# Will this change to a Trainium2 kernel pass its check?

The kernel runs 3 model parts in a row (pe, gru, lumina) on the 8 cores of one Trainium2 chip. It is written with Tile and Bass and kept as a source tree under src/, which a build step joins into one file. The check builds it, runs it in the instruction-level simulator with the race detector on, and compares the outputs with a reference. The source before the change passes.

## The change

~~~diff
--- a/src/common/vectors.py
+++ b/src/common/vectors.py
@@ -33,7 +33,7 @@
     flat = ap[:, :].flatten() if len(ap.shape) == 2 else ap[:]
     return flat.rearrange("(r p) -> r p", p=P)
 def load_early(k, batch):
-    sb, ins, engine = k.sb, k.ins, k.nc.scalar
+    sb, ins, engine = k.sb, k.ins, k.nc.gpsimd
     batch.load(engine, sb.v_ga[:, :], ins["pe_g_a"][:].rearrange("(p c) -> p c", c=8))
     batch.load(engine, sb.v_ba[:, :], ins["pe_b_a"][:].rearrange("(p c) -> p c", c=8))
     for i, name in enumerate(("pe_b_q", "pe_b_k", "pe_b_v")):
--- a/src/pe/attention.py
+++ b/src/pe/attention.py
@@ -5,7 +5,7 @@
 BANKS_MAX, BANKS_SCORE, BANKS_OUT, BANKS_EARLY = banks.of("max")[::2], banks.of("score"), banks.of("out"), banks.of("tile")
 JOBS = [(j, h) for j in range(len(CHUNKS)) for h in range(2)]
 LEAD = 1
-EARLY = 2
+EARLY = 1
 LATER = (1, 3)
 class State:
     def __init__(self, k):
@@ -89,9 +89,9 @@
     maxes = s.maxes
     units = [unit for job in JOBS for unit in units_of(job)]
     later = {}
-    for _ in range(5):
+    for call in p.beside:
         maxes.pop(0)()
-    p.rest()
+        call()
     for _ in range(LEAD):
         maxes.pop(0)()
     for i in range(len(units) + 2 + LATER[-1]):
@@ -101,7 +101,7 @@
             maxes.pop(0)()
         if 2 <= i < len(units) + 2:
             job, t, tiles = units[i - 2]
-            k.pe.after(k.dve, p.values[2] if t + tiles > 8 else None)
+            k.pe.after(k.dve, p.values[min((t + tiles - 1) // 4, 2)])
             value(k, s, job, t, tiles)
             if t + tiles == TILES:
                 later[i + LATER[0]] = lambda job=job: invert(k, s, job)
--- a/src/pe/first.py
+++ b/src/pe/first.py
@@ -1,12 +1,14 @@
-from src.common import banks, rope, tables
+from src.common import banks, rope
+from src.common.warm import warm
 from src.pe import attention, norm, project
 from src.pe.config import CHUNKS, TILES, by_block
 IDLE = {0: 10, 1: 3, 2: 3, 3: 3}
-def blank(k):
-    nc, sb = k.nc, k.sb
-    k.pool.chain(nc.gpsimd.memset(sb.pe_va[:, :, 64:192], 1.0))
-    k.pool.chain(nc.gpsimd.memset(sb.pe_qa[64:128, :, :], 0.0))
-    return k.pool.chain(nc.gpsimd.memset(sb.pe_ka[64:128, :, :], 1.0))
+def blank(k, i):
+    sb, j, h = k.sb, i // 2 % 2, i % 2
+    cols = slice(640 * j, 640 * j + 640)
+    part, value = ((sb.pe_qa[64:128, h, cols], 0.0), (sb.pe_ka[64:128, h, cols], 1.0), (sb.pe_va[:, 5 * h : 5 * h + 5, 64:192], 1.0))[i // 4]
+    k.pool.after(k.pool, k.pool.n)
+    return k.pool.chain(k.nc.gpsimd.memset(part, value))
 class First:
     def __init__(self, k, loads):
         self.k, self.loads, self.n, self.p = k, loads, norm.Norm(), project.Chunks()
@@ -15,6 +17,7 @@
         for t in tiles:
             norm.stats(self.k, self.n, t, self.loads.x[t])
             norm.rows(self.k, self.n, t)
+            self.p.blank = blank(self.k, t)
     def scale(self, t):
         norm.scale(self.k, self.n, t)
     def turn(self, t):
@@ -27,8 +30,8 @@
         self.k.pe.after(self.k.dve, self.scaled)
     def product(self, i, which):
         project.product(self.k, self.p, i, CHUNKS[i], which)
-    def value_product(self, i):
-        self.marks[i] = project.value_product(self.k, self.p, i, CHUNKS[i])
+    def value_product(self, i, *tiles):
+        self.marks[i] = project.value_product(self.k, self.p, i, CHUNKS[i], tiles)
     def values(self, i):
         project.values(self.k, self.p, i, CHUNKS[i], self.marks[i], self.bias)
     def spread(self, i):
@@ -41,8 +44,6 @@
         project.turn(self.k, self.p, i, CHUNKS[i], self.tables[i], which, line or self.k.act, bank)
 def run(k, loads):
     f = First(k, loads)
-    f.p.blank = blank(k)
-    tables.use(k, tables.GATES)
     loads.consts.done(k.pe)
     f.stats(0, 1)
     for t in range(3):
@@ -56,6 +57,7 @@
     f.fold()
     f.spread(0)
     f.turn(4)
+    warm(k, project.BANK_SPARE, 5)
     f.scale(5)
     f.stats(6)
     f.ready(0)
@@ -70,41 +72,39 @@
     f.stats(8)
     f.scale(7)
     f.turn(7)
-    f.value_product(0)
+    f.value_product(0, 0, 1, 2, 3)
     f.table(1)
     f.stats(9)
     f.spread(2)
     f.scale(8)
     f.turn(8)
+    f.scale(9)
+    f.rotate(0, 1)
     f.ready(1)
     f.product(1, 1)
-    f.scale(9)
     f.turn(9)
-    f.rotate(0, 1)
     f.rotate(0, 0, line=k.dve)
+    f.product(1, 0)
     f.values(0)
-    f.product(1, 0)
     f.table(2)
     f.rotate(1, 1)
     s = attention.begin(k, f.p, f.n)
     s.early(k, 2)
     f.ready(2)
     f.product(2, 1)
-    s.early(k, 2)
+    f.rotate(1, 0)
+    s.early(k, 1)
+    f.product(2, 0)
     f.rotate(2, 1)
-    f.product(2, 0)
-    s.early(k, 2)
-    f.value_product(1)
-    s.early(k, 2)
-    f.rotate(1, 0)
-    f.values(1)
-    f.value_product(2)
+    s.early(k, 1)
     p = f.p
-    k.norms, p.last, p.angles = f.n, f.marks[2], f.tables[2]
-    def rest():
+    k.norms, p.tables = f.n, f.tables[2]
+    def last():
         k.pe.after(k.act, k.act.n)
         f.rotate(2, 0, project.BANK_SPARE)
+        f.values(1)
+        f.value_product(2, 0, 1)
         f.values(2)
-    p.rest = rest
+    p.beside = (lambda: None, lambda: f.value_product(1, 0, 1), lambda: f.value_product(1, 2, 3), lambda: None, last)
     return p, s
 
--- a/src/pe/layer.py
+++ b/src/pe/layer.py
@@ -17,7 +17,8 @@
     loads = Loads(k)
     load.x_tiles(k, loads.x)
     consts.load(k, loads.consts)
-    load.projection_weights(k, loads.qkv, loads.x[0])
+    tables.use(k, tables.GATES)
+    load.projection_weights(k, loads.qkv)
     vectors.load_early(k, loads.early)
     load.angles(k, loads.angles)
     vectors.load_late(k, loads.late)
@@ -29,7 +30,7 @@
     for key, out, in_ in (*load.output_weights(k), *load.up_weights(k), *load.down_weights(k)[:4]):
         k.stream.push(key, out, in_)
     projected, s = first.run(k, loads)
-    k.pe.after(k.act, projected.angles)
+    k.pe.after(k.act, projected.tables)
     k.cols = vectors.turn(k, loads.late, project.BANK_SPARE)
     silu = mod.condition(k, (k.pool, k.cols))
     attention.run(k, projected, s)
--- a/src/pe/load.py
+++ b/src/pe/load.py
@@ -13,8 +13,7 @@
     mine = x[bass.ds(k.pid, 1)]
     batch.load(nc.sync, sb.pe_xo[:, 0], mine[0:1, 0:8].squeeze(0))
     batch.load(nc.sync, sb.pe_xo[0:32, 1], mine[0:1, 8:10].squeeze(0))
-def projection_weights(k, batch, first):
-    first.done(k.act)
+def projection_weights(k, batch):
     for i, name in enumerate(("pe_w_q", "pe_w_k", "pe_w_v")):
         batch.load(k.nc.scalar, k.sb.w_qkv[:, i], k.ins[name][:, :].rearrange("(p k) n -> p k n", k=8))
 def output_weights(k):
--- a/src/pe/project.py
+++ b/src/pe/project.py
@@ -40,12 +40,12 @@
     before = s.turns.get((i - 2, which))
     k.act.after(k.dve, before.raw if before else None)
     s.raw[i, which] = k.act.mark(nc.scalar.activation(out=sb.pe_qb[:, i % 2, which, 0:n], in_=ps, func=ACT.Identity, bias=sb.v_cqk[:, which : which + 1], scale=1.0))
-def value_product(k, s, i, chunk):
+def value_product(k, s, i, chunk, tiles):
     nc, sb = k.nc, k.sb
     _, _, t0, n, _, _ = chunk
     ps = sb.bank(BANK_V)[:, 0:n]
     k.pe.after(k.dve, s.values.get(i - 1))
-    for t in range(n // P):
+    for t in tiles:
         for c in range(KC):
             at = t0 + t * P
             inst = nc.tensor.matmul(ps[:, t * P : (t + 1) * P], lhsT=sb.pe_hT[:, c, at : at + P], rhs=sb.w_qkv[:, 2, c], start=(c == 0), stop=(c == KC - 1))
~~~

## Review

The change moves the early vector loads to the gpsimd queue, splits the blanking memsets per tile, splits the value product by tiles and reorders the first phase. This look asks what src/pe/project.py does with blank, turns, values and BANK_V, since the split value product lives there.

~~~text
$ cat -n src/pe/project.py | sed -n '1,80p'
1	from src.common import banks, rope
2	from src.common.names import ACT, ALU, P
3	from src.pe.config import KC
4	BANK_Q, BANK_K, BANKS_TURN, BANK_V, BANK_SPARE = (banks.of(n) for n in ("q", "k", "pair", "v", "spare"))
5	def fold(k, weights, early):
6	    nc, sb = k.nc, k.sb
7	    weights.done(k.pe)
8	    early.done(k.pe)
9	    ps, pv = sb.bank(BANK_Q), sb.bank(BANK_K)[:, 0:P]
10	    for i in range(2):
11	        for c in range(KC):
12	            nc.tensor.matmul(ps[:, i : i + 1], lhsT=sb.w_qkv[:, i, c], rhs=sb.v_ba[:, c : c + 1], start=(c == 0), stop=False)
13	        inst = nc.tensor.matmul(ps[:, i : i + 1], lhsT=sb.v_bqkv[:, i], rhs=sb.k_ones[0:1, 0:1], start=False, stop=True)
14	    qk = k.pe.mark(inst)
15	    for c in range(KC):
16	        nc.tensor.matmul(pv, lhsT=sb.v_ba[:, c : c + 1].broadcast_to([P, P]), rhs=sb.w_qkv[:, 2, c], start=(c == 0), stop=False)
17	    v = k.pe.mark(nc.tensor.matmul(pv, lhsT=sb.k_ones[0:1, :], rhs=sb.v_bqkv[:, 2], start=False, stop=True))
18	    early.done(k.dve)
19	    gains = k.dve.mark(nc.vector.tensor_copy(sb.v_gaf[:, :], sb.v_ga[:, :]))
20	    k.dve.after(k.pe, qk)
21	    nc.vector.tensor_copy(sb.v_cqk[:, :], ps[:, 0:2])
22	    k.act.after(k.pe, v)
23	    bias = k.act.mark(nc.scalar.copy(sb.pe_cvb[:, :], pv))
24	    k.dve.after(k.pe, v)
25	    k.dve.after(k.dve, gains)
26	    for c in range(KC):
27	        inst = nc.vector.tensor_scalar_mul(sb.w_qkv[:, :, c], sb.w_qkv[:, :, c], sb.v_gaf[:, c : c + 1])
28	    return k.dve.mark(inst), bias
29	class Chunks:
30	    def __init__(self):
31	        self.raw, self.turns, self.values = {}, {}, {}
32	def product(k, s, i, chunk, which):
33	    nc, sb = k.nc, k.sb
34	    _, _, t0, n, _, _ = chunk
35	    ps = sb.bank((BANK_Q, BANK_K)[which])[:, 0:n]
36	    k.pe.after(k.act, s.raw.get((i - 1, which)))
37	    for c in range(KC):
38	        inst = nc.tensor.matmul(ps, lhsT=sb.w_qkv[:, which, c], rhs=sb.pe_hT[:, c, t0 : t0 + n], start=(c == 0), stop=(c == KC - 1))
39	    k.act.after(k.pe, k.pe.mark(inst))
40	    before = s.turns.get((i - 2, which))
41	    k.act.after(k.dve, before.raw if before else None)
42	    s.raw[i, which] = k.act.mark(nc.scalar.activation(out=sb.pe_qb[:, i % 2, which, 0:n], in_=ps, func=ACT.Identity, bias=sb.v_cqk[:, which : which + 1], scale=1.0))
43	def value_product(k, s, i, chunk):
44	    nc, sb = k.nc, k.sb
45	    _, _, t0, n, _, _ = chunk
46	    ps = sb.bank(BANK_V)[:, 0:n]
47	    k.pe.after(k.dve, s.values.get(i - 1))
48	    for t in range(n // P):
49	        for c in range(KC):
50	            at = t0 + t * P
51	            inst = nc.tensor.matmul(ps[:, t * P : (t + 1) * P], lhsT=sb.pe_hT[:, c, at : at + P], rhs=sb.w_qkv[:, 2, c], start=(c == 0), stop=(c == KC - 1))
52	    return k.pe.mark(inst)
53	def turn(k, s, i, chunk, tables, which, line, bank=None):
54	    sb = k.sb
55	    _, _, t0, n, _, _ = chunk
56	    cols, dst = slice(t0, t0 + n), (sb.pe_qa, sb.pe_ka)[which]
57	    k.dve.after(k.act, tables)
58	    before, t1, t2 = s.turns.get((i - 1, which)), sb.pe_t1[:, which, 0:n], sb.pe_t2[:, which, 0:n]
59	    mark = rope.products(k, sb.pe_qb[:, i % 2, which, 0:n], (k.act, s.raw[i, which]), sb.pe_cosT[:, cols], sb.pe_sinT[:, cols], t1, t2, before.turned if before else None)
60	    if before:
61	        before.hold(k.pe)
62	    outs = [(slice(0, 64), dst[0:64, 0, cols], line), (slice(64, 128), dst[0:64, 1, cols], line)]
63	    s.turns[i, which] = rope.add(k, mark, BANKS_TURN[which] if bank is None else bank, n, t1, t2, outs)
64	def values(k, s, i, chunk, mark, bias):
65	    nc, sb = k.nc, k.sb
66	    _, _, t0, n, _, _ = chunk
67	    ps = sb.bank(BANK_V)[:, 0:n].rearrange("p (t f) -> p t f", f=P)
68	    a, tiles = t0 // P, n // P
69	    k.dve.after(k.pe, mark)
70	    k.dve.after(k.act, bias)
71	    for h, at in ((0, 0), (1, 192)):
72	        add = sb.pe_cvb[:, 64 * h : 64 * h + 64].unsqueeze(1).broadcast_to([P, tiles, 64])
73	        inst = nc.vector.tensor_tensor(out=sb.pe_va[:, a : a + tiles, at : at + 64], in0=ps[:, :, 64 * h : 64 * h + 64], in1=add, op=ALU.add)
74	    s.values[i] = k.dve.mark(inst)
~~~

Lines 43 to 74 of src/pe/project.py show that values for a chunk waits for one mark on the tensor engine. This look asks what begin and run in src/pe/attention.py wait for.

~~~text
$ cat -n src/pe/attention.py | sed -n '76,135p'
76	def begin(k, p, n):
77	    for which in range(2):
78	        p.turns[0, which].hold(k.pe)
79	    k.pe.after(k.pool, p.blank)
80	    k.pe.after(k.act, n.copied[TILES - 1])
81	    return State(k)
82	def run(k, p, s):
83	    for i in (1, 2):
84	        p.turns[i, 1].hold(k.pe)
85	    for which in range(2):
86	        k.pe.after(k.act, p.raw[2, which])
87	    k.pe.after(*s.early_ring.read[s.early_ring.count - 1])
88	    tables.use(k, tables.ATTENTION)
89	    maxes = s.maxes
90	    units = [unit for job in JOBS for unit in units_of(job)]
91	    later = {}
92	    for _ in range(5):
93	        maxes.pop(0)()
94	    p.rest()
95	    for _ in range(LEAD):
96	        maxes.pop(0)()
97	    for i in range(len(units) + 2 + LATER[-1]):
98	        if i < len(units):
99	            score(k, s, *units[i])
100	        if maxes:
101	            maxes.pop(0)()
102	        if 2 <= i < len(units) + 2:
103	            job, t, tiles = units[i - 2]
104	            k.pe.after(k.dve, p.values[2] if t + tiles > 8 else None)
105	            value(k, s, job, t, tiles)
106	            if t + tiles == TILES:
107	                later[i + LATER[0]] = lambda job=job: invert(k, s, job)
108	                later[i + LATER[1]] = lambda job=job: divide(k, s, job)
109	        if i in later:
110	            later[i]()
111	    return s
~~~

The tensor-engine and pool orders depend on the mark, chain and after helpers, whose file has not been shown. This look asks where those helpers, and the names last, angles, rest and beside, are defined or used in src/.

~~~text
$ grep -rnE 'def (mark|chain|after|hold|done|load|use|raw|turned|warm|of|bank)\b|\.(last|angles|beside|rest)\b|BANK_V|BANK_SPARE' src
src/pe/first.py:13:        self.angles, self.marks, self.tables = rope.Tables(k.sb.pe_angx, project.BANK_SPARE), {}, {}
src/pe/first.py:21:        norm.turn(self.k, self.n, t, banks.of("tile"), project.BANK_SPARE, IDLE.get(t, 0))
src/pe/first.py:36:        self.loads.angles.done(self.k.pool)
src/pe/first.py:37:        self.make = self.angles.spread(self.k, [(sb.pe_angn[:, a, c[0] : c[0] + c[1]], by_block(out, c)) for a, out in enumerate((sb.pe_cosT, sb.pe_sinT))])
src/pe/first.py:103:    k.norms, p.last, p.angles = f.n, f.marks[2], f.tables[2]
src/pe/first.py:106:        f.rotate(2, 0, project.BANK_SPARE)
src/pe/first.py:108:    p.rest = rest
src/pe/layer.py:14:        self.angles, self.own = Batch(tc, "angles"), Batch(tc, "own")
src/pe/layer.py:22:    load.angles(k, loads.angles)
src/pe/layer.py:32:    k.pe.after(k.act, projected.angles)
src/pe/layer.py:33:    k.cols = vectors.turn(k, loads.late, project.BANK_SPARE)
src/pe/project.py:4:BANK_Q, BANK_K, BANKS_TURN, BANK_V, BANK_SPARE = (banks.of(n) for n in ("q", "k", "pair", "v", "spare"))
src/pe/project.py:46:    ps = sb.bank(BANK_V)[:, 0:n]
src/pe/project.py:67:    ps = sb.bank(BANK_V)[:, 0:n].rearrange("p (t f) -> p t f", f=P)
src/pe/attention.py:94:    p.rest()
src/gru/layer.py:22:        self.last = mark
src/gru/layer.py:32:    steps.run(k, g, entry.last, {0: start, 4: beside((angles, fold.shift)), 5: seed}, fills)
src/common/warm.py:1:def warm(k, bank, count):
src/common/arena.py:31:    def bank(self, first, count=1):
src/common/banks.py:60:def of(name):
src/common/lines.py:7:    def mark(self, inst):
src/common/lines.py:11:    def chain(self, inst):
src/common/lines.py:15:    def after(self, line, value):
src/common/lines.py:22:    def load(self, engine, out, in_):
src/common/lines.py:26:    def done(self, line):
src/common/tables.py:5:def use(k, name):
src/common/consts.py:20:def load(k, batch):
src/common/rope.py:34:    def hold(self, line):
src/build.py:158:def load(name):
src/lumina/output.py:6:BANKS, BANKS_SUM, BANKS_NORM, BANK_SPARE = (banks.of(n) for n in ("part", "sum", "l_norm", "warm_wo2"))
src/lumina/output.py:27:    warm(k, BANK_SPARE, 3)
src/lumina/output.py:41:        consts.eps(k, EPS), BANKS_NORM, sb.l_h2[:, :, :], sb.l_g2[:, :], mod.vector(k, SHIFT_M, 0, KC), lambda i: warm(k, BANK_SPARE, (4, 8)[i]), gather,
src/lumina/enter.py:33:    load.angles(k, batch)
src/lumina/attention.py:5:BANKS_MAX, BANKS_ROW, BANKS_SCORE, BANKS_OUT, BANK_SPARE = (banks.of(n) for n in ("l_max", "l_row", "l_score", "l_out", "warm_att"))
src/lumina/attention.py:29:        warm(k, BANK_SPARE, 1)
~~~

The grep printed src/common/lines.py lines 7 to 26 as the definitions of mark, chain, after, load and done. This look asks what each one emits, above all what after does with the current count of its own line.

~~~text
$ cat -n src/common/lines.py | sed -n '1,45p'
1	class Line:
2	    def __init__(self, tc, engine, name):
3	        self.e, self.name = engine, name
4	        self.sem = tc.alloc_semaphore(f"line_{name}")
5	        self.n = 0
6	        self.seen = {}
7	    def mark(self, inst):
8	        inst.then_inc(self.sem, 1)
9	        self.n += 1
10	        return self.n
11	    def chain(self, inst):
12	        value = self.mark(inst)
13	        self.after(self, value)
14	        return value
15	    def after(self, line, value):
16	        if value and self.seen.get(line.name, 0) < value:
17	            self.e.wait_ge(line.sem, value)
18	            self.seen[line.name] = value
19	class Batch:
20	    def __init__(self, tc, name):
21	        self.name, self.sem, self.n = name, tc.alloc_semaphore(f"batch_{name}"), 0
22	    def load(self, engine, out, in_):
23	        engine.dma_start(out=out, in_=in_).then_inc(self.sem, 16)
24	        self.n += 16
25	        return self
26	    def done(self, line):
27	        if line.seen.get(self.name, 0) < self.n:
28	            line.e.wait_ge(self.sem, self.n)
29	            line.seen[self.name] = self.n
~~~

The grep printed src/common/rope.py line 34 as the definition of hold, and src/pe/project.py lines 59 to 63 build on products and add there. This look asks which waits each of them places and which engine makes the outputs.

~~~text
$ cat -n src/common/rope.py | sed -n '1,75p'
1	from src.common.names import P
2	class Tables:
3	    def __init__(self, wide, bank):
4	        self.wide, self.bank, self.turned, self.copied = wide, bank, 0, 0
5	    def add(self, k, jobs):
6	        self.spread(k, jobs)()
7	    def spread(self, k, jobs):
8	        nc, sb = k.nc, k.sb
9	        k.pool.after(k.pe, self.turned)
10	        for i, (angles, _) in enumerate(jobs):
11	            n = angles.shape[1]
12	            for h in range(2):
13	                src = angles.unsqueeze(3).broadcast_to([P, n, 32, 2])
14	                spread = k.pool.mark(nc.gpsimd.tensor_copy(self.wide[:, 4 * i : 4 * i + n, h], src))
15	        return lambda: self.turn(k, jobs, spread)
16	    def turn(self, k, jobs, spread):
17	        nc, sb = k.nc, k.sb
18	        k.pe.after(k.pool, spread)
19	        k.pe.after(k.act, self.copied)
20	        ps = sb.bank_bf(self.bank)
21	        for i, (angles, _) in enumerate(jobs):
22	            for t in range(angles.shape[1]):
23	                src = self.wide[:, 4 * i + t].rearrange("p h i two -> p (h i two)")
24	                inst = nc.tensor.transpose(ps[:, (4 * i + t) * P : (4 * i + t + 1) * P], src, sb.k_ident[:, :])
25	        self.turned = k.pe.mark(inst)
26	        k.act.after(k.pe, self.turned)
27	        for i, (angles, out) in enumerate(jobs):
28	            cols = ps[:, 4 * i * P : (4 * i + angles.shape[1]) * P]
29	            self.copied = k.act.mark(nc.scalar.copy(out, cols.rearrange("p (t c b) -> p t c b", c=8, b=16)))
30	        return self.copied
31	class Turn:
32	    def __init__(self, raw, turned, read):
33	        self.raw, self.turned, self.read = raw, turned, read
34	    def hold(self, line):
35	        for pair in self.read:
36	            line.after(*pair)
37	def products(k, raw, raw_mark, cos, sin, t1, t2, free):
38	    k.dve.after(*raw_mark)
39	    k.dve.after(k.pe, free)
40	    k.nc.vector.tensor_mul(t1, raw, cos)
41	    return k.dve.mark(k.nc.vector.tensor_mul(t2, raw, sin))
42	def add(k, mark, bank, n, t1, t2, outs):
43	    nc, sb = k.nc, k.sb
44	    ps = sb.bank(bank)[:, 0:n]
45	    k.pe.after(k.dve, mark)
46	    nc.tensor.matmul(ps, lhsT=sb.k_ident[:, :], rhs=t1, start=True, stop=False)
47	    turned = k.pe.mark(nc.tensor.matmul(ps, lhsT=sb.k_turn[:, :], rhs=t2, start=False, stop=True))
48	    read = []
49	    for rows, dst, line in outs:
50	        line.after(k.pe, turned)
51	        read.append((line, line.mark((nc.scalar.copy if line is k.act else nc.vector.tensor_copy)(dst, ps[rows]))))
52	    return Turn(mark, turned, read)
~~~

Line.after waits for the value it is handed, and skips an empty value or one its own line has already waited for. This look asks what the layer runs between first.run and attention.run, and what it streams.

~~~text
$ cat -n src/pe/layer.py | sed -n '1,70p'
1	from src.common import banks, consts, tables, vectors
2	from src.common.lines import Batch
3	from src.common.warm import warm
4	from src.gru import layer as gru_layer
5	from src.lumina import layer as lumina_layer
6	from src.lumina import load as lumina_load
7	from src.lumina import mod
8	from src.pe import attention, first, load, mlp, output, project
9	from src.pe.config import TILES
10	class Loads:
11	    def __init__(self, k):
12	        tc = k.tc
13	        self.early, self.late, self.consts, self.qkv = (Batch(tc, n) for n in ("early", "late", "consts", "qkv"))
14	        self.angles, self.own = Batch(tc, "angles"), Batch(tc, "own")
15	        self.x = [Batch(tc, f"x{t}") for t in range(TILES)]
16	def start(k):
17	    loads = Loads(k)
18	    load.x_tiles(k, loads.x)
19	    consts.load(k, loads.consts)
20	    load.projection_weights(k, loads.qkv, loads.x[0])
21	    vectors.load_early(k, loads.early)
22	    load.angles(k, loads.angles)
23	    vectors.load_late(k, loads.late)
24	    return loads
25	def run(k):
26	    nc, sb = k.nc, k.sb
27	    loads = start(k)
28	    loads.x[TILES - 1].done(k.sp)
29	    for key, out, in_ in (*load.output_weights(k), *load.up_weights(k), *load.down_weights(k)[:4]):
30	        k.stream.push(key, out, in_)
31	    projected, s = first.run(k, loads)
32	    k.pe.after(k.act, projected.angles)
33	    k.cols = vectors.turn(k, loads.late, project.BANK_SPARE)
34	    silu = mod.condition(k, (k.pool, k.cols))
35	    attention.run(k, projected, s)
36	    k.sp.after(k.pe, projected.turns[2, 0].turned)
37	    k.sp.after(k.dve, projected.turns[2, 0].raw)
38	    load.own_rows(k, loads.own)
39	    for key, out, in_ in (*load.down_weights(k)[4:], *lumina_load.mod_weights(k)[:1]):
40	        k.stream.push(key, out, in_)
41	    warm(k, attention.BANKS_SCORE[1], 12)
42	    mod_loads = lumina_load.mod_weights(k)
43	    k.x.arrived(k.sp, "mix2")
44	    for (key, out, in_), free in zip(mod_loads[1:3], ((k.pe, s.weighed[2, 1, 9]), (k.dve, s.divided[2, 1]))):
45	        k.stream.push(key, out, in_, [free])
46	    x_mark = output.own_transposed(k, loads.own, (s.max_ring.read[s.max_ring.count - 1],) * 2)
47	    k.stream.push(*mod_loads[3], [(k.dve, x_mark)])
48	    def idle(i):
49	        if i == 0:
50	            k.pe.after(k.dve, s.divided[2, 1])
51	            mod.columns(k, silu, (6, 7))
52	            warm(k, banks.of("warm_wo"), 4)
53	        else:
54	            k.mod = mod.columns(k, silu, (0, 1, 2, 3, 4, 5, 8))
55	            warm(k, banks.of("warm_wo"), 4)
56	    h2 = output.run(k, x_mark, s, idle)
57	    tables.use(k, tables.GELU)
58	    act, x2_mark = mlp.up(k, h2, (mod.BANK, mod.send(k, k.mod, h2)))
59	    tables.use(k, tables.GATES)
60	    for line in (k.act, k.dve):
61	        k.x.departed(line, k.x.sent)
62	    gru_layer.prefetch(k, lumina_load.projection_weights(k))
63	    lumina_layer.prefetch_early(k)
64	    k.gains = mod.gains(k)
65	    entry = gru_layer.Entry(k, gru_layer.small_loads(k, [(k.pe, k.wo_done)]))
66	    angles = lumina_layer.Angles(k)
67	    return mlp.down(k, act, x2_mark, entry.chunk), entry, angles
~~~

The value products of chunks 1 and 2 now run inside attention.run, where src/pe/project.py line 51 still reads pe_hT and w_qkv. This look asks where pe_hT, w_qkv, pe_PT0, pe_cvb, pe_va, v_bqkv, pe_qa and pe_ka are placed and who else names them.

~~~text
$ grep -rnE 'pe_hT|w_qkv|pe_PT0|pe_cvb|pe_va\b|v_bqkv|"pe_qa|"pe_ka' src
src/pe/first.py:7:    k.pool.chain(nc.gpsimd.memset(sb.pe_va[:, :, 64:192], 1.0))
src/pe/norm.py:40:    dst = sb.pe_hT[:, :, at : at + n].rearrange("p k (c i b) -> p k i c b", c=8, i=blocks)[:, :, t - first]
src/pe/project.py:12:            nc.tensor.matmul(ps[:, i : i + 1], lhsT=sb.w_qkv[:, i, c], rhs=sb.v_ba[:, c : c + 1], start=(c == 0), stop=False)
src/pe/project.py:13:        inst = nc.tensor.matmul(ps[:, i : i + 1], lhsT=sb.v_bqkv[:, i], rhs=sb.k_ones[0:1, 0:1], start=False, stop=True)
src/pe/project.py:16:        nc.tensor.matmul(pv, lhsT=sb.v_ba[:, c : c + 1].broadcast_to([P, P]), rhs=sb.w_qkv[:, 2, c], start=(c == 0), stop=False)
src/pe/project.py:17:    v = k.pe.mark(nc.tensor.matmul(pv, lhsT=sb.k_ones[0:1, :], rhs=sb.v_bqkv[:, 2], start=False, stop=True))
src/pe/project.py:23:    bias = k.act.mark(nc.scalar.copy(sb.pe_cvb[:, :], pv))
src/pe/project.py:27:        inst = nc.vector.tensor_scalar_mul(sb.w_qkv[:, :, c], sb.w_qkv[:, :, c], sb.v_gaf[:, c : c + 1])
src/pe/project.py:38:        inst = nc.tensor.matmul(ps, lhsT=sb.w_qkv[:, which, c], rhs=sb.pe_hT[:, c, t0 : t0 + n], start=(c == 0), stop=(c == KC - 1))
src/pe/project.py:51:            inst = nc.tensor.matmul(ps[:, t * P : (t + 1) * P], lhsT=sb.pe_hT[:, c, at : at + P], rhs=sb.w_qkv[:, 2, c], start=(c == 0), stop=(c == KC - 1))
src/pe/project.py:72:        add = sb.pe_cvb[:, 64 * h : 64 * h + 64].unsqueeze(1).broadcast_to([P, tiles, 64])
src/pe/project.py:73:        inst = nc.vector.tensor_tensor(out=sb.pe_va[:, a : a + tiles, at : at + 64], in0=ps[:, :, 64 * h : 64 * h + 64], in1=add, op=ALU.add)
src/pe/plan.py:6:    ("w_qkv", W_QKV, (P, 3, 8, P), BF, "start", "qkv"),
src/pe/plan.py:12:    ("pe_hT", A0, (P, 8, 1280), BF, "start", "qkv"),
src/pe/plan.py:17:    ("pe_cvb", A0 + 28672, (P, P), F32, "start", "qkv"),
src/pe/plan.py:18:    ("pe_qa", A0 + 29184, (P, 2, 1280), BF, "start", "att"),
src/pe/plan.py:19:    ("pe_ka", A0 + 34304, (P, 2, 1280), BF, "start", "att"),
src/pe/plan.py:20:    ("pe_va", A0 + 39424, (P, 10, 256), BF, "start", "att"),
src/pe/plan.py:24:    ("v_bqkv", A0 + 53504, (1, 3, P), BF, "start", "qkv"),
src/pe/plan.py:27:    ("pe_PT0", A0, (P, 10, 512), BF, "att", "att"),
src/pe/attention.py:43:    probs = (sb.pe_PT0, sb.pe_PT1)[h]
src/pe/attention.py:52:    probs = (sb.pe_PT0, sb.pe_PT1)[h]
src/pe/attention.py:56:        s.weighed[j, h, u] = softmax.value_unit(k, sb.bank(BANKS_OUT[h])[:, 0:n], sb.pe_va[:, u, h * P : h * P + P], probs[:, u, 0:n], s.scored[job, t], u == 0, u == TILES - 1)
src/pe/load.py:19:        batch.load(k.nc.scalar, k.sb.w_qkv[:, i], k.ins[name][:, :].rearrange("(p k) n -> p k n", k=8))
src/common/vectors.py:40:        batch.load(engine, sb.v_bqkv[:, i], ins[name][:].rearrange("(r p) -> r p", r=1))
src/lumina/project.py:22:        inst = nc.tensor.matmul(ps, lhsT=sb.l_w_qkv[:, c, i * P : (i + 1) * P], rhs=sb.l_nall[:, :, c], start=False, stop=(c == XC - 1), skip_group_check=True)
src/lumina/project.py:42:            inst = nc.tensor.matmul(rows, lhsT=sb.l_nall[:, 4 * t + i, c], rhs=sb.l_w_qkv[:, c, 384:576], start=False, stop=(c == XC - 1), skip_group_check=True)
src/lumina/plan.py:7:    ("l_w_qkv", W0, (P, 12, 576), BF, "down", "l_qkv"),
src/lumina/fold.py:18:        inst = k.nc.scalar.activation(out=self.first[c][:, :], in_=k.sb.l_w_qkv[:, c], func=ACT.Copy, scale=k.sb.l_g1[:, c : c + 1])
src/lumina/fold.py:28:                inst = k.nc.tensor.matmul(out, lhsT=lhs, rhs=sb.l_w_qkv[:, c, at : at + n], start=c < 4, stop=c >= KC - 4, skip_group_check=True)
src/lumina/fold.py:41:                w = sb.l_w_qkv[:, :, at : at + n]
src/lumina/load.py:7:    return [(f"l_qkv{i}", sb.l_w_qkv[:, :, at : at + src.shape[2]], src) for i, (at, src) in enumerate(parts)]
~~~

src/pe/layer.py lines 36 to 40 load own rows and push down_weights[4:] and mod_weights[:1] behind waits on turns[2, 0], while the changed last issues value_product(2) after rotate(2, 0). This look asks which tiles overlap w_qkv, pe_hT and pe_cvb in the plan.

~~~text
$ cat -n src/pe/plan.py | sed -n '1,70p'
1	from src.common.names import BF, F32, P
2	W_QKV, W_O, W_UP, W_DN, A0 = 4096, 10240, 26624, 92160, 157696
3	X_TILES = W_DN + 45056
4	DN_HEAD = 16
5	ROWS = (
6	    ("w_qkv", W_QKV, (P, 3, 8, P), BF, "start", "qkv"),
7	    ("w_o", W_O, (P, 8, 1024), BF, "start", "wo"),
8	    ("w_up", W_UP, (P, 8, 8, 512), BF, "start", "up"),
9	    ("w_dn", W_DN, (P, DN_HEAD, 1024), BF, "start", "down"),
10	    ("w_dn_tail", W_DN + DN_HEAD * 2048, (P, 32 - DN_HEAD, 1024), BF, "att", "down"),
11	    ("pe_x", X_TILES, (P, 10, 1024), BF, "start", "qkv"),
12	    ("pe_hT", A0, (P, 8, 1280), BF, "start", "qkv"),
13	    ("pe_hn", W_DN + 32768, (P, 4, 1024), BF, "start", "qkv"),
14	    ("pe_qb", A0 + 20736, (P, 2, 2, 512), BF, "start", "qkv"),
15	    ("pe_t1", A0 + 26624, (P, 2, 512), BF, "start", "qkv"),
16	    ("pe_t2", W_DN + 40960, (P, 2, 512), BF, "start", "qkv"),
17	    ("pe_cvb", A0 + 28672, (P, P), F32, "start", "qkv"),
18	    ("pe_qa", A0 + 29184, (P, 2, 1280), BF, "start", "att"),
19	    ("pe_ka", A0 + 34304, (P, 2, 1280), BF, "start", "att"),
20	    ("pe_va", A0 + 39424, (P, 10, 256), BF, "start", "att"),
21	    ("pe_cosT", A0 + 44544, (P, 1280), BF, "start", "qkv"),
22	    ("pe_sinT", A0 + 47104, (P, 1280), BF, "start", "qkv"),
23	    ("pe_mixall", A0 + 49664, (P, 8, 160), BF, "start", "wo"),
24	    ("v_bqkv", A0 + 53504, (1, 3, P), BF, "start", "qkv"),
25	    ("pe_angn", A0 + 52224, (P, 2, 10, 32), BF, "start", "qkv"),
26	    ("pe_angx", W_DN + 43008, (P, 8, 2, 32, 2), BF, "start", "qkv"),
27	    ("pe_PT0", A0, (P, 10, 512), BF, "att", "att"),
28	    ("pe_PT1", A0 + 10240, (P, 10, 512), BF, "att", "att"),
29	    ("pe_m2", A0 + 20480, (P, 2, 4, 2), F32, "att", "att"),
30	    ("pe_m1", A0 + 20608, (P, 2, 4), BF, "att", "att"),
31	    ("pe_ln", A0 + 20672, (P, 512), F32, "att", "att"),
32	    ("pe_rl", A0 + 22720, (P, 512), F32, "att", "att"),
33	    ("pe_mix", A0 + 24768, (P, 8, 160), BF, "att", "wo"),
34	    ("pe_xo", A0 + 44544, (P, 2, 1024), BF, "att", "att"),
35	    ("pe_xT", A0 + 52224, (P, 8, 160), BF, "att", "wo"),
36	    ("pe_x2", A0, (P, 8, 160), F32, "wo", "down"),
37	    ("pe_x2b", A0 + 5120, (P, 8, 160), BF, "wo", "wo"),
38	    ("pe_c", A0 + 7680, (P, 8, 160), F32, "wo", "wo"),
39	    ("pe_sq", A0 + 12800, (P, 8, 160), BF, "wo", "wo"),
40	    ("pe_h2", A0 + 15360, (P, 8, 160), BF, "wo", "up"),
41	    ("pe_rstd", A0 + 17920, (P, 2, 160), F32, "wo", "wo"),
42	    ("pe_hid", A0 + 29184, (P, 32, 160), BF, "up", "down"),
43	    ("pe_y0", A0 + 19200, (P, 8, 160), BF, "down", "l_att"),
44	    ("pe_y0n", A0 + 21760, (P, 2, 1024), BF, "down", "l_qkv"),
45	)
~~~

src/pe/layer.py line 40 pushes transfers without a free argument, so the order of the stream itself matters. This look asks which waits src/common/stream.py places on the sp engine before it issues a transfer.

~~~text
$ cat -n src/common/stream.py | sed -n '1,40p'
1	LANES = 6
2	class Stream:
3	    def __init__(self, tc, sp):
4	        self.sp = sp
5	        self.sems = [tc.alloc_semaphore(f"stream_{i}") for i in range(LANES)]
6	        self.count = 0
7	        self.at = {}
8	    def push(self, key, out, in_, free=(), most=LANES):
9	        i, lane = self.count, self.count % LANES
10	        if i >= most:
11	            self.arrived(self.sp, i - most)
12	        for line, mark in free:
13	            self.sp.after(line, mark)
14	        self.sp.e.dma_start(out=out, in_=in_).then_inc(self.sems[lane], 16)
15	        self.at[key] = i
16	        self.count += 1
17	    def pieces(self, key, parts, free=(), most=LANES):
18	        for i, (out, in_) in enumerate(parts):
19	            self.push((key, i), out, in_, free, most)
20	        self.at[key] = self.count - 1, len(parts)
21	    def wait(self, line, key):
22	        last, count = self.at[key] if isinstance(self.at[key], tuple) else (self.at[key], 1)
23	        for i in range(max(last - count + 1, last - LANES + 1), last + 1):
24	            self.arrived(line, i)
25	    def arrived(self, line, i):
26	        lane, value = i % LANES, 16 * (i // LANES + 1)
27	        name = f"stream_{lane}"
28	        if line.seen.get(name, 0) < value:
29	            line.e.wait_ge(self.sems[lane], value)
30	            line.seen[name] = value
~~~

src/pe/plan.py places w_dn_tail, pe_xo and pe_PT0 clear of w_qkv at 4096 to 10240, and pe_xo clear of pe_hT and pe_cvb. This look asks where the first mod weight, pushed behind the waits on turns[2, 0] and on earlier transfers, is written.

~~~text
$ grep -rnE 'mod_w|def mod_weights|l_mod|w_mod|w_ada|m_w' src/lumina
src/lumina/output.py:6:BANKS, BANKS_SUM, BANKS_NORM, BANK_SPARE = (banks.of(n) for n in ("part", "sum", "l_norm", "warm_wo2"))
src/lumina/plan.py:9:    ("l_w_mod0", A0 + 29184, (P, 12, 640), BF, "wo", "wo"),
src/lumina/plan.py:10:    ("l_w_mod3", A0 + 44544, (P, 12, 128), BF, "wo", "wo"),
src/lumina/plan.py:11:    ("l_w_mod1", 4096, (P, 12, 256), BF, "att", "wo"),
src/lumina/plan.py:12:    ("l_w_mod2", A0 + 20736, (P, 12, 128), BF, "wo", "wo"),
src/lumina/plan.py:17:    ("l_modown", 3296, (P, 9), F32, "start", "gru"),
src/lumina/plan.py:18:    ("l_mod", 3360, (P, 8, 9), F32, "start", "end"),
src/lumina/plan.py:74:MIDDLE_USE = ("k_mats", "k_eps", "g_yT", "g_y1", "l_mod", "l_g2", "l_recv", "l_x2", "l_xT", "l_x2b", "l_c", "l_sq2", "l_rstd", "l_h2", "l_h2all")
src/lumina/plan.py:76:    "k_mats", "l_mod", "l_recv", "l_x2", "l_h2all", "l_w_gate", "l_w_up", "l_w_down", "l_sg", "l_hid", "l_send", "l_c2", "l_y", "l_yn",
src/lumina/mod.py:7:    return k.sb.l_mod[:, :, :].rearrange("p r j -> p (r j)")[:, at : at + count]
src/lumina/mod.py:19:    w, key, at = {5: (sb.l_w_mod2, "l_mod2", 0), 6: (sb.l_w_mod1, "l_mod0", 0), 7: (sb.l_w_mod1, "l_mod0", 1), 8: (sb.l_w_mod3, "l_mod3", 0)}.get(
src/lumina/mod.py:20:        j, (sb.l_w_mod0, "l_mod1", j)
src/lumina/mod.py:36:    k.pool.after(k.dve, read := k.dve.mark(nc.vector.tensor_add(sb.l_modown[:, :], sb.bank(BANK)[:, 0:9], vectors.col(k, "lumina_b_mod", 0, 9))))
src/lumina/mod.py:37:    k.x.gather("mod", sb.l_mod[:, :, :], sb.l_modown[:, :])
src/lumina/load.py:11:def mod_weights(k):
src/lumina/load.py:12:    sb, src = k.sb, rows(k, "lumina_w_mod")
src/lumina/load.py:13:    parts = ((sb.l_w_mod1, 768, 256), (sb.l_w_mod0, 0, 640), (sb.l_w_mod2, 640, 128), (sb.l_w_mod3, 1024, 128))
src/lumina/load.py:14:    return [(f"l_mod{i}", dst[:, :, :], src[:, :, at : at + n]) for i, (dst, at, n) in enumerate(parts)]
~~~

src/lumina/plan.py line 11 puts l_w_mod1 at 4096, the bytes of w_qkv, and src/pe/layer.py line 40 pushes it with no free mark. This look asks what else in src/ uses the sp engine, and where the exchange functions are defined, since a wait there on sp would come first.

~~~text
$ grep -rnE 'k\.sp\b|nc\.sync|self\.sp\b|def (scatter|gather|send|arrived|departed)|Line\(' src
src/main.py:16:        self.pe, self.act, self.dve = Line(tc, nc.tensor, "pe"), Line(tc, nc.scalar, "act"), Line(tc, nc.vector, "dve")
src/main.py:17:        self.pool, self.sp = Line(tc, nc.gpsimd, "pool"), Line(tc, nc.sync, "sp")
src/main.py:18:        self.stream, self.x = Stream(tc, self.sp), Exchange(tc, nc)
src/pe/layer.py:28:    loads.x[TILES - 1].done(k.sp)
src/pe/layer.py:36:    k.sp.after(k.pe, projected.turns[2, 0].turned)
src/pe/layer.py:37:    k.sp.after(k.dve, projected.turns[2, 0].raw)
src/pe/layer.py:43:    k.x.arrived(k.sp, "mix2")
src/pe/load.py:6:        batches[t].load(k.nc.sync, k.sb.pe_x[:, t], k.ins["pe_x"][t * 128 : (t + 1) * 128, :])
src/pe/load.py:9:        batch.load(k.nc.sync, k.sb.pe_angn[:, i], k.ins[name][:, :].rearrange("(t p) d -> p t d", p=128))
src/pe/load.py:14:    batch.load(nc.sync, sb.pe_xo[:, 0], mine[0:1, 0:8].squeeze(0))
src/pe/load.py:15:    batch.load(nc.sync, sb.pe_xo[0:32, 1], mine[0:1, 8:10].squeeze(0))
src/schedule.py:45:    def send_early():
src/schedule.py:52:            out.arrived(k, k.sp)
src/schedule.py:53:        k.x.arrived(k.sp, "h2b")
src/schedule.py:61:        y2.arrived(k, k.sp)
src/common/stream.py:4:        self.sp = sp
src/common/stream.py:11:            self.arrived(self.sp, i - most)
src/common/stream.py:13:            self.sp.after(line, mark)
src/common/stream.py:14:        self.sp.e.dma_start(out=out, in_=in_).then_inc(self.sems[lane], 16)
src/common/stream.py:25:    def arrived(self, line, i):
src/common/results.py:7:    def send(self, k, at, n, src, *ready, cols=slice(None)):
src/common/results.py:13:    def arrived(self, k, line):
src/common/results.py:22:            k.nc.sync.dma_start(out=dst[i], in_=src[i], cond=k.pid < 1)
src/common/vectors.py:42:    ins, engine = k.ins, k.nc.sync
src/common/exchange.py:6:    def send(self, key, dst, src, behind=None, **pattern):
src/common/exchange.py:14:    def gather(self, key, dst, src, behind=None):
src/common/exchange.py:16:    def scatter(self, key, dst, src, behind=None):
src/common/exchange.py:18:    def arrived(self, line, key):
src/common/exchange.py:23:    def departed(self, line, sent):
src/lumina/reduce.py:11:def send(k, key, spreads, behind):
src/lumina/output.py:35:    def gather(half, mark):
src/lumina/mod.py:31:def send(k, mark, past):
~~~

The waits of the sp engine before the mod transfer decide whether anything later than turns[2, 0] orders it. This look asks which names in the exchange code carry the scatter and the engine it issues on.

~~~text
$ grep -rnE 'scatter|remote|dma_start|\.e\.|collective' src/common
src/common/sections.py:12:            line.e.nop().then_inc(fin, 1)
src/common/lines.py:17:            self.e.wait_ge(line.sem, value)
src/common/lines.py:23:        engine.dma_start(out=out, in_=in_).then_inc(self.sem, 16)
src/common/lines.py:28:            line.e.wait_ge(self.sem, self.n)
src/common/stream.py:14:        self.sp.e.dma_start(out=out, in_=in_).then_inc(self.sems[lane], 16)
src/common/stream.py:29:            line.e.wait_ge(self.sems[lane], value)
src/common/results.py:16:        line.e.clobber_nop([line.e.lower_ap(self.buf[:, :, :])])
src/common/results.py:17:        line.e.nop().then_inc(self.got, 1)
src/common/results.py:22:            k.nc.sync.dma_start(out=dst[i], in_=src[i], cond=k.pid < 1)
src/common/exchange.py:10:        self.nc.gpsimd.remote_dma_broadcast_einops(dst, src, sem, self.left, **pattern)
src/common/exchange.py:11:        self.sent += self.nc.gpsimd.remote_dma_broadcast_local_sem_inc
src/common/exchange.py:16:    def scatter(self, key, dst, src, behind=None):
src/common/exchange.py:21:            line.e.wait_ge(sem, value)
src/common/exchange.py:25:            line.e.wait_ge(self.left, sent)
~~~

The scatter issues on gpsimd at src/common/exchange.py line 10, and the listed sp waits before line 40 of src/pe/layer.py end with turns[2, 0]. The sp line in src/main.py line 17 is a plain Line. This hand-in asks whether the check reports the unordered write of l_w_mod1 over w_qkv.

## Verdict

1. The change delays value_product(1) and value_product(2) into attention.run. In the new last, value_product(2, 0, 1) follows rotate(2, 0), and waits for values(1).
2. Heaviest risk: w_qkv lies at 4096, 3*8*128*2 = 6144 bytes (src/pe/plan.py 2, 6). l_w_mod1 lies at 4096, 12*256*2 = 6144 bytes (src/lumina/plan.py 11). src/pe/layer.py 39-40 pushes mod_weights[:1] without free; lines 36-37 make sp wait for turned and raw of turns[2, 0]. Before, value_product(2) preceded rotate(2, 0) on the tensor engine, so turned covered its reads. Now they come after turned. stream.py 10-14 adds waits for earlier transfers alone; the scatter is on gpsimd (exchange.py 10). Nothing orders the write after the reads: data race.
3. pe_xo and w_dn_tail avoid pe_hT and w_qkv (plan.py 6-34); closed.
4. Blanking: ten pieces cover the parts of the three tiles that were blanked before, and begin waits for the last (attention.py 79); closed.
5. Early vectors on gpsimd: early.done waits for the full count (lines.py 26-29, project.py 8, 18); closed.

Forecast: data race.

## The check

~~~text
tile_stack_pe_gru_lumina.py: 47 modules, 2041 lines
E   concourse.bass_interp.WorkerRaceCondition: Worker process crashed during simulation: 1 (exit code 1), 2 (exit code 1), 3 (exit code 1), 4 (exit code 1), 5 (exit code 1), 6 (exit code 1), 7 (exit code 1), 8 (exit code 1)
E   Worker 1 raised bass_rust.RaceCondition: Single-core race (core 0)
E   WRITE(timed_kernel/l_w_mod1_179) without proper synchronization with prior op READ(timed_kernel/w_qkv_117) which is PE instruction #301, but this WRITE is only synchronized with PE instructions through #292. The current op is SDMA packets on HWDGE queue of SP (qSPDynamicHW) engines 0,1,2,3,4,5,6,7,8,9,10,11,12,13,14,15 (#47 on engine 0).
E   Prior Instruction I-950 :  PE Matmult out=[dt.float32@psum_banks_set+3200:[[4096, 128], [1, 128]]] in=[dt.bfloat16@timed_kernel/w_qkv_117_set+2048:[[3072, 128], [1, 128]], dt.bfloat16@timed_kernel/pe_hT_123_set+1152:[[10240, 128], [1, 128]]] start_tensor_calc=True stop_tensor_calc=False tile_size=(128, 128) tile_position=(0, 0)  layer=timed_kernel
E   Current Instruction I-1471 :  SP DMACopy wait:S[stream_0]>=48 out=[dt.bfloat16@timed_kernel/l_w_mod1_179_set:[[3072, 128], [256, 12], [1, 256]]] in=[dt.bfloat16@lumina_w_mod_set+768:[[1152, 128], [147456, 12], [1, 256]]] queue=qSPDynamicHW mode=Copy oob_is_err=True cce_op=AluOpType.bypass single_packet=False ant_dge_precooked=True  update:S[stream_0]+=16 layer=timed_kernel
E   Prior READ AP: PhysicalAccessPattern(ap=[[3072, 128], [1, 128]], offset=2048, dtype=dt.bfloat16, dynamic_ap_info=None, memref='timed_kernel/w_qkv_117', memsetref='timed_kernel/w_qkv_117_set', shape_register=None, bass_ap=None)
E   Current WRITE AP: PhysicalAccessPattern(ap=[[3072, 128], [256, 12], [1, 256]], offset=0, dtype=dt.bfloat16, dynamic_ap_info=None, memref='timed_kernel/l_w_mod1_179', memsetref='timed_kernel/l_w_mod1_179_set', shape_register=None, bass_ap=None)
E   Shadow view of prior READ:167
E   Shadow view of current WRITE:631
E   Prior Instruction Traceback:
E     File "test_sim_stack_pe_gru_lumina.py", line 1161, in test_tile_stack_pe_gru_lumina
E       _rtest()
E     File "test_sim_stack_pe_gru_lumina.py", line 867, in test_tile_stack_pe_gru_lumina
E       _ret = tile_stack_pe_gru_lumina_kernel(tc, ins, outs)
E     File "src/main.py:36, in tile_stack_pe_gru_lumina_kernel
E       schedule__run(k)
E     File "src/schedule.py:15, in schedule__run
E       schedule__stages(k)
E     File "src/schedule.py:20, in schedule__stages
E       y, entry, angles = pe_layer__run(k)
E     File "src/pe/layer.py:36, in pe_layer__run
E       pe_attention__run(k, projected, s)
E     File "src/pe/attention.py:94, in pe_attention__run
E       call()
E     File "src/pe/first.py:106, in last
E       f.value_product(2, 0, 1)
E     File "src/pe/first.py:34, in value_product
E       self.marks[i] = pe_project__value_product(self.k, self.p, i, pe_config__CHUNKS[i], tiles)
E     File "src/pe/project.py:51, in pe_project__value_product
E       inst = nc.tensor.matmul(ps[:, t * common_names__P : (t + 1) * common_names__P], lhsT=sb.pe_hT[:, c, at : at + common_names__P], rhs=sb.w_qkv[:, 2, c], start=(c == 0), stop=(c == pe_config__KC - 1))
E   Current Instruction Traceback:
E     File "test_sim_stack_pe_gru_lumina.py", line 1161, in test_tile_stack_pe_gru_lumina
E       _rtest()
E     File "test_sim_stack_pe_gru_lumina.py", line 867, in test_tile_stack_pe_gru_lumina
E       _ret = tile_stack_pe_gru_lumina_kernel(tc, ins, outs)
E     File "src/main.py:36, in tile_stack_pe_gru_lumina_kernel
E       schedule__run(k)
E     File "src/schedule.py:15, in schedule__run
E       schedule__stages(k)
E     File "src/schedule.py:20, in schedule__stages
...
E     File "src/common/stream.py:14, in push
E       self.sp.e.dma_start(out=out, in_=in_).then_inc(self.sems[lane], 16)
E   caused by RuntimeError: in instruction I-1471: OpDebugInfo(OpDebugInfoData { op_name: None, tensorizer_id: None, filename: Some("tile_stack_pe_gru_lumina.py"), lineno: Some(119), bass_funcname: Some("common_stream__Stream.push"), kernel_name: Some("test_tile_stack_pe_gru_lumina:timed_kernel"), 
E   (The other workers' errors are in this exception's `raised`, and on stderr.)
1 failed
~~~

## Finding the cause

The result answered yes: the race detector names the write of l_w_mod1 against the value_product(2) read of w_qkv. This patch asks whether the check passes once sp also waits for the vector mark of values(2), which itself waits for that product.

The message names the sp transfer into l_w_mod1, pushed at src/pe/layer.py line 41 of the changed source (line 40 in the listing), against the tensor read of w_qkv in value_product(2, 0, 1) at src/pe/project.py line 51, called from last at src/pe/first.py line 106. Both tiles fill 4096 to 10240. The sp engine is synchronized with tensor instructions through #292, while the read is #301. Lines 37 and 38 of the changed src/pe/layer.py (36 and 37 in the listing) wait for turned and raw of turns[2, 0]; the change moved value_product(2) behind rotate(2, 0), so turned no longer covers it. The mark values[2] is made on the vector engine after dve.after(pe, mark) at project.py line 69, so it comes after the last product, and it is later on the vector line than raw, so it also covers what raw covered.

~~~diff
--- a/src/pe/layer.py
+++ b/src/pe/layer.py
@@ -35,7 +35,7 @@
     silu = mod.condition(k, (k.pool, k.cols))
     attention.run(k, projected, s)
     k.sp.after(k.pe, projected.turns[2, 0].turned)
-    k.sp.after(k.dve, projected.turns[2, 0].raw)
+    k.sp.after(k.dve, projected.values[2])
     load.own_rows(k, loads.own)
     for key, out, in_ in (*load.down_weights(k)[4:], *lumina_load.mod_weights(k)[:1]):
         k.stream.push(key, out, in_)
~~~

The race between l_w_mod1 and w_qkv likely disappears, since sp reaches the transfer after values(2), which follows the value products on the tensor engine. The wait is for an earlier mark, so no cycle should arise, and the whole check likely passes with correct values.

~~~text
tile_stack_pe_gru_lumina.py: 47 modules, 2041 lines
Relative error of output 0 in the simulator: 2.944e-03
Relative error of output 1 in the simulator: 4.073e-03
Relative error of output 2 in the simulator: 4.553e-03
1 passed
~~~

## Why

l_w_mod1 and w_qkv both occupy 4096 to 10240. src/pe/layer.py pushes the first mod weight on the sp queue without a free mark, after sp has waited for turned and raw of turns[2, 0]. Before the change, value_product(2) was issued ahead of rotate(2, 0) on the tensor engine; the new last in src/pe/first.py issues it afterwards, so turned no longer covers its reads of w_qkv. The first run raised RaceCondition: a read at PE instruction #301, with the write synchronized through #292. Replacing the wait on raw with one on values[2], and nothing else, made the check pass.

In these versions, the write over w_qkv passed when sp awaited a mark made after value_product(2) (turned before, values[2] in the patch), and raced when that product followed rotate(2, 0) and sp awaited turned and raw.

Read before the verdict: src/pe/project.py:1-80, src/pe/attention.py:76-135, src/common/lines.py:1-45, src/common/rope.py:1-75, src/pe/layer.py:1-70, src/pe/plan.py:1-70, src/common/stream.py:1-40.
